# Will this change to a Trainium2 kernel pass its check?

The kernel runs 3 model parts in a row (fastc, vitl, phimoe) on the 8 cores of one Trainium2 chip. It is written with Tile and Bass and kept as a source tree under src/, which a build step joins into one file. The check builds it, runs it in the instruction-level simulator with the race detector on, and compares the outputs with a reference. The source before the change passes.

## The change

~~~diff
--- a/src/common/norms.py
+++ b/src/common/norms.py
@@ -42,44 +42,46 @@
     return list(range(tiles)) if alone else [k for j in range(half) for k in (half + j, j)]
 class Turner:
     def __init__(self, m, done, home, rows, p=None):
-        self.m, self.done, self.home, self.rows, self.p, self.free = m, done, home, rows, p or slice(0, 128), [None, None]
+        self.m, self.done, self.home, self.rows, self.p, self.free = m, done, home, rows, p or slice(0, 128), {}
         self.pitch = self.p.stop - self.p.start
-    def flip(self, src, tiles, xn=None):
+    def flip(self, src, tiles, xn=None, first=6):
         m, half, ticks = self.m, tiles // 2, []
         for i in range(2):
-            m.pe.wait(xn, self.free[i])
+            m.pe.wait(xn, self.free.get(first + i))
             for j in range(half):
-                to = m.arena.bank16(6 + i)[:, j * self.pitch : (j + 1) * self.pitch]
+                to = m.arena.bank16(first + i)[:, j * self.pitch : (j + 1) * self.pitch]
                 t = m.nc.tensor.transpose(to, src(i * half + j), m.const.ident[self.p, self.p])
             ticks.append(m.pe.did(t))
-        self.flipped = ticks
-        return ticks
-    def _bank(self, i, half):
-        return self.m.arena.bank16(6 + i)[:, 0 : half * self.pitch].rearrange("p (k t) -> p k t", t=self.pitch)
-    def plain(self, out, tiles, cols=None):
-        m, half, ticks, cols = self.m, tiles // 2, [], cols or slice(0, self.rows)
+        self.flipped = first, ticks
+        self.done.at(ticks[1], m.arena.pairs[first // 2])
+        return self.flipped
+    def _bank(self, b, half):
+        return self.m.arena.bank16(b)[:, 0 : half * self.pitch].rearrange("p (k t) -> p k t", t=self.pitch)
+    def _read(self, b, tick):
+        self.free[b] = tick
+        self.done.at(tick, self.m.arena.pairs[b // 2], self.home)
+    def plain(self, out, tiles, of=None):
+        m, half, ticks, (first, flipped) = self.m, tiles // 2, [], of or self.flipped
         for i, line in enumerate((m.act, m.dve)):
-            line.wait(self.flipped[i])
-            src, dst = self._bank(i, half)[:, :, cols], out[:, i * half : (i + 1) * half, :]
-            self.free[i] = line.did(m.nc.scalar.copy(out=dst, in_=src) if i == 0 else m.nc.vector.tensor_copy(out=dst, in_=src))
-            ticks += [self.free[i]] * half
-            self.done.at(self.free[i], m.arena.pairs[3], self.home)
+            line.wait(flipped[i])
+            src, dst = self._bank(first + i, half)[:, :, 0 : self.rows], out[:, i * half : (i + 1) * half, :]
+            t = line.did(m.nc.scalar.copy(out=dst, in_=src) if i == 0 else m.nc.vector.tensor_copy(out=dst, in_=src))
+            self._read(first + i, t)
+            ticks += [t] * half
         return ticks
     def scaled(self, out, tiles, gain, bias, func=ACT.Identity, alone=False):
-        m, half, ticks = self.m, tiles // 2, []
+        m, half, ticks, (first, flipped) = self.m, tiles // 2, [], self.flipped
         for i in range(2):
             by_act = i == 0 or alone or func != ACT.Identity
             line = m.act if by_act else m.dve
-            line.wait(self.flipped[i])
+            line.wait(flipped[i])
             for j in range(half):
-                k, src = i * half + j, self._bank(i, half)[:, j, 0 : self.rows]
+                k, src = i * half + j, self._bank(first + i, half)[:, j, 0 : self.rows]
                 if by_act:
                     t = m.nc.scalar.activation(out=out[:, k, :], in_=src, func=func, scale=gain(k), bias=bias(k))
                 else:
                     t = m.nc.vector.tensor_scalar(out[:, k, :], src, gain(k), bias(k), ALU.mult, ALU.add)
                 ticks.append(line.did(t))
-            self.free[i] = ticks[-1]
-            self.done.at(ticks[-1], m.arena.pairs[3], self.home)
-        self.done.at(self.flipped[1], m.arena.pairs[3])
+            self._read(first + i, ticks[-1])
         return ticks
 
--- a/src/fastc/attend.py
+++ b/src/fastc/attend.py
@@ -36,7 +36,7 @@
         m.pe.wait(rest, zero)
         a = Attention(m, 0.125, *items(m, f), f.rinv, m.const.tops)
         a.play(ORDER)
-        stay_warm(m, 8, a.pair_free[0])
+        stay_warm(m, 12, a.pair_free[0])
         m.act.did(nc.scalar.activation(out=f.rinv[:, 3:4], in_=m.const.half[0:ROWS, 0:1], func=m.fn.Silu))
         done.pe = [f.qT, f.kT, f.rest, f.V, m.const.tops, m.const.minus, m.const.ident, m.const.pick, *f.PT, *m.arena.pairs]
         done.act = [f.qT, f.rinv, m.const.half, *f.PT, *m.arena.pairs[2:]]
--- a/src/fastc/conv.py
+++ b/src/fastc/conv.py
@@ -4,21 +4,20 @@
 from src.common.norms import Turner, in_turn
 from src.common.warm import keep_warm, stay_warm
 from src.fastc.config import EPS, GROUPS, HALO, ROWS, TAPS, WINDOW
-def project(m, f, done, key, w, hT, order):
+def project(m, f, done, key, w, hT, order, bank):
     nc, pe, dve, made = m.nc, m.pe, m.dve, []
     for g in range(GROUPS):
-        add_row(m, m.arena.bank(4 + g)[0:ROWS, :], *f.row(key), ROWS)
+        add_row(m, m.arena.bank(bank + g)[0:ROWS, :], *f.row(key), ROWS)
     for g in range(GROUPS):
-        ps, ticks = m.arena.bank(4 + g)[0:ROWS, :], hT(g)
+        ps, ticks = m.arena.bank(bank + g)[0:ROWS, :], hT(g)
         for n, k in enumerate(order):
             pe.wait(ticks[k])
             last = nc.tensor.matmul(ps, lhsT=f.hT[:, g, k, :], rhs=w[:, k, :], start=False, stop=n == 3)
         made.append(pe.did(last))
     def add(g):
         dve.wait(made[g])
-        t = dve.did(nc.vector.tensor_tensor(f.x[:, g, :], m.arena.bank(4 + g)[0:ROWS, :], f.x[:, g, :], ALU.add))
-        if key == "b_pw2":
-            done.at(t, m.arena.pairs[2])
+        t = dve.did(nc.vector.tensor_tensor(f.x[:, g, :], m.arena.bank(bank + g)[0:ROWS, :], f.x[:, g, :], ALU.add))
+        done.at(t, m.arena.pairs[bank // 2])
         return f.x[:, g, :], t
     out = f.norm.norm_both(m, [lambda: add(0), lambda: add(1)], EPS)
     for g in range(GROUPS if key == "b_pw2" else 0):
@@ -55,16 +54,20 @@
         turner = Turner(m, done, f.hT, ROWS)
         for c in (slice(0, HALO), slice(HALO + WINDOW, 224)):
             zero = pool.did(nc.gpsimd.memset(f.u[:, :, c], 0.0))
+        mix_block = lambda g: lambda k: f.mix_got[:, g, 128 * k : 128 * k + 128]
+        mixT = {}
         def turned_mix(g):
-            turner.flip(lambda k: f.mix_got[:, g, 128 * k : 128 * k + 128], 4)
-            return turner.plain(f.hT[:, g, :, :], 4)
-        xn = project(m, f, done, "b_o", f.wo, turned_mix, in_turn(4))
+            if g == 0:
+                of = [turner.flip(mix_block(j), 4, first=first) for j, first in enumerate((6, 0))]
+                mixT.update((j, turner.plain(f.hT[:, j, :, :], 4, of[j])) for j in range(GROUPS))
+            return mixT[g]
+        xn = project(m, f, done, "b_o", f.wo, turned_mix, in_turn(4), 4)
         done.at(pe.now(), f.wo)
-        keep_warm(m, 7)
+        keep_warm(m, 6)
         hT = []
         for g in range(GROUPS):
             turner.flip(xn_block(g), 4, xn[g])
-            keep_warm(m, 3 if g else 6)
+            keep_warm(m, 2 if g else 6)
             hT.append(turner.scaled(f.hT[:, g, :, :], 4, lambda k: f.cols("g_c", k), lambda k: f.cols("b_c", k), alone=g == 0))
         made = gates = gated(m, f, hT)
         done.at(act.now(), f.gate, m.arena.pairs[0])
@@ -79,20 +82,18 @@
                     last = nc.tensor.matmul(ps, lhsT=f.u[:, t, c : c + 128], rhs=f.diag[:, t, j, :], start=j == 0, stop=j == TAPS - 1)
             conved.append((m.arena.bank(4 + g)[0:ROWS, :], pe.did(last)))
         xn = s.norm_both(m, [lambda: conved[0], lambda: conved[1]], EPS)
-        keep_warm(m, 4)
         def turned_dw(g):
             turner.flip(xn_block(g), 4, xn[g])
             keep_warm(m, 2, 3)
             return turner.scaled(f.hT[:, g, :, :], 4, lambda k: f.cols("g_dw", k), lambda k: f.cols("b_dw", k), ACT.Silu)
         done.at(pe.now(), f.u)
         done.at(gates, f.gate, f.u, m.arena.pairs[1])
-        pe.wait(xn[1])
-        project(m, f, done, "b_pw2", f.pw2, turned_dw, range(4))
+        project(m, f, done, "b_pw2", f.pw2, turned_dw, range(4), 0)
         done.at(pe.now(), f.hT)
-        stay_warm(m, 7)
+        stay_warm(m, 4)
         done.pe = [f.mix_got, m.const.ident, m.const.pick, f.rows, f.pw1, f.diag, f.pw2, *m.arena.pairs[0:3]]
         done.act = [f.late.cols]
-        done.dve = [f.x, *s.own(), f.late.cols, f.mask]
+        done.dve = [f.x, *s.own(), f.late.cols, f.mask, m.arena.pairs[2]]
         done.pool = [s.rstd, s.mv, m.const.half]
         done.at(zero, f.u)
 
~~~

## Review

The change makes Turner use banks chosen by its caller, moves the b_pw2 projection to banks 0 and 1, and drops a wait on xn[1]. What do lines 1 to 80 of src/fastc/conv.py say about the order of bank users and the waits around them?

~~~text
$ cat -n src/fastc/conv.py | sed -n '1,80p'
1	from src.common.consts import add_row
2	from src.common.engines import Banks, section
3	from src.common.names import ACT, ALU
4	from src.common.norms import Turner, in_turn
5	from src.common.warm import keep_warm, stay_warm
6	from src.fastc.config import EPS, GROUPS, HALO, ROWS, TAPS, WINDOW
7	def project(m, f, done, key, w, hT, order):
8	    nc, pe, dve, made = m.nc, m.pe, m.dve, []
9	    for g in range(GROUPS):
10	        add_row(m, m.arena.bank(4 + g)[0:ROWS, :], *f.row(key), ROWS)
11	    for g in range(GROUPS):
12	        ps, ticks = m.arena.bank(4 + g)[0:ROWS, :], hT(g)
13	        for n, k in enumerate(order):
14	            pe.wait(ticks[k])
15	            last = nc.tensor.matmul(ps, lhsT=f.hT[:, g, k, :], rhs=w[:, k, :], start=False, stop=n == 3)
16	        made.append(pe.did(last))
17	    def add(g):
18	        dve.wait(made[g])
19	        t = dve.did(nc.vector.tensor_tensor(f.x[:, g, :], m.arena.bank(4 + g)[0:ROWS, :], f.x[:, g, :], ALU.add))
20	        if key == "b_pw2":
21	            done.at(t, m.arena.pairs[2])
22	        return f.x[:, g, :], t
23	    out = f.norm.norm_both(m, [lambda: add(0), lambda: add(1)], EPS)
24	    for g in range(GROUPS if key == "b_pw2" else 0):
25	        done.at(out[g], f.norm.xn[g])
26	    return out
27	def gated(m, f, hT):
28	    nc, pe, act, dve = m.nc, m.pe, m.act, m.dve
29	    gates, values, (rows, at) = Banks(m, (0, 1)), Banks(m, (2, 3)), f.row("b_pw1")
30	    for t in range(4):
31	        b = [gates.take(), values.take()]
32	        ps = [m.arena.bank(i)[:, 0:WINDOW] for i in b]
33	        nc.tensor.matmul(ps[1], lhsT=rows[:, t * 128 : t * 128 + 128], rhs=m.const.pick[:, at, 0:WINDOW], start=True, stop=False)
34	        for j, c in ((0, 512 + t * 128), (1, t * 128)):
35	            out = ps[j].rearrange("p (g t) -> p g t", g=GROUPS)
36	            for n, k in enumerate(in_turn(4)):
37	                pe.wait(hT[0][k], hT[1][k])
38	                last = nc.tensor.matmul(out, lhsT=f.pw1[:, k, c : c + 128], rhs=f.hT[:, :, k, :], start=j == 0 and n == 0, stop=n == 3)
39	            ready = pe.did(last)
40	            if j == 0:
41	                act.wait(ready)
42	                gate = act.did(nc.scalar.activation(out=f.gate[:, t, :], in_=ps[0], func=ACT.Tanh, scale=0.5, bias=f.gate_bias(t)))
43	                gates.give(b[0], gate)
44	        dve.wait(ready, gate)
45	        made = dve.did(nc.vector.scalar_tensor_tensor(f.u[:, t, HALO : HALO + WINDOW], f.gate[:, t, :], 1.0, ps[1], ALU.add, ALU.mult))
46	        values.give(b[1], made)
47	    dve.wait(made)
48	    for side, c in ((0, HALO), (1, WINDOW)):
49	        made = dve.did(nc.vector.tensor_scalar(f.u[:, :, c : c + HALO], f.u[:, :, c : c + HALO], f.mask[:, side : side + 1], None, ALU.mult))
50	    return made
51	def conv(m, f):
52	    nc, pe, act, dve, pool, s = m.nc, m.pe, m.act, m.dve, m.pool, f.norm
53	    xn_block = lambda g: lambda k: s.xn[g][:, 128 * k : 128 * k + 128]
54	    with section(m, "conv") as done:
55	        turner = Turner(m, done, f.hT, ROWS)
56	        for c in (slice(0, HALO), slice(HALO + WINDOW, 224)):
57	            zero = pool.did(nc.gpsimd.memset(f.u[:, :, c], 0.0))
58	        def turned_mix(g):
59	            turner.flip(lambda k: f.mix_got[:, g, 128 * k : 128 * k + 128], 4)
60	            return turner.plain(f.hT[:, g, :, :], 4)
61	        xn = project(m, f, done, "b_o", f.wo, turned_mix, in_turn(4))
62	        done.at(pe.now(), f.wo)
63	        keep_warm(m, 7)
64	        hT = []
65	        for g in range(GROUPS):
66	            turner.flip(xn_block(g), 4, xn[g])
67	            keep_warm(m, 3 if g else 6)
68	            hT.append(turner.scaled(f.hT[:, g, :, :], 4, lambda k: f.cols("g_c", k), lambda k: f.cols("b_c", k), alone=g == 0))
69	        made = gates = gated(m, f, hT)
70	        done.at(act.now(), f.gate, m.arena.pairs[0])
71	        keep_warm(m, 2, 5)
72	        pe.wait(made, zero)
73	        conved = []
74	        for g in range(GROUPS):
75	            for t in range(4):
76	                ps = m.arena.bank(4 + g)[:, t * 128 : t * 128 + 128]
77	                for j in range(TAPS):
78	                    c = g * ROWS + j
79	                    last = nc.tensor.matmul(ps, lhsT=f.u[:, t, c : c + 128], rhs=f.diag[:, t, j, :], start=j == 0, stop=j == TAPS - 1)
80	            conved.append((m.arena.bank(4 + g)[0:ROWS, :], pe.did(last)))
~~~

Hazards named: the conv matmuls still accumulate in banks 4 and 5 while the b_pw2 rows now open banks 0 and 1; the mix turns reuse 0 and 1 at the section start; section-end tickets change. What do the last lines of conv.py declare at section end?

~~~text
$ cat -n src/fastc/conv.py | sed -n '80,110p'
80	            conved.append((m.arena.bank(4 + g)[0:ROWS, :], pe.did(last)))
81	        xn = s.norm_both(m, [lambda: conved[0], lambda: conved[1]], EPS)
82	        keep_warm(m, 4)
83	        def turned_dw(g):
84	            turner.flip(xn_block(g), 4, xn[g])
85	            keep_warm(m, 2, 3)
86	            return turner.scaled(f.hT[:, g, :, :], 4, lambda k: f.cols("g_dw", k), lambda k: f.cols("b_dw", k), ACT.Silu)
87	        done.at(pe.now(), f.u)
88	        done.at(gates, f.gate, f.u, m.arena.pairs[1])
89	        pe.wait(xn[1])
90	        project(m, f, done, "b_pw2", f.pw2, turned_dw, range(4))
91	        done.at(pe.now(), f.hT)
92	        stay_warm(m, 7)
93	        done.pe = [f.mix_got, m.const.ident, m.const.pick, f.rows, f.pw1, f.diag, f.pw2, *m.arena.pairs[0:3]]
94	        done.act = [f.late.cols]
95	        done.dve = [f.x, *s.own(), f.late.cols, f.mask]
96	        done.pool = [s.rstd, s.mv, m.const.half]
97	        done.at(zero, f.u)
~~~

Lines 93 to 97 of conv.py fill the section's done lists, engine by engine, and add the zero tick for f.u; section comes from src/common/engines.py. How do wait, did, now, at, section and Banks order accesses?

~~~text
$ cat -n src/common/engines.py | sed -n '1,55p'
1	from contextlib import contextmanager
2	class Line:
3	    def __init__(self, sem, engine):
4	        self.engine, self.sem, self.n, self.seen = engine, sem, 0, {}
5	    def did(self, ins):
6	        ins.then_inc(self.sem, 1)
7	        self.n += 1
8	        return self, self.n
9	    def wait(self, *ticks):
10	        for tick in ticks:
11	            if tick is None:
12	                continue
13	            line, n = tick
14	            if self.seen.get(line, 0) < n:
15	                self.engine.wait_ge(line.sem, n)
16	                self.seen[line] = n
17	    def now(self):
18	        return self, self.n
19	class Done:
20	    def __init__(self):
21	        self.pe, self.act, self.dve, self.pool, self.more = [], [], [], [], {}
22	    def at(self, tick, *tensors):
23	        line, n = tick
24	        self.more.setdefault((line.sem, n), []).extend(tensors)
25	@contextmanager
26	def section(m, name):
27	    lines = {"pe": m.pe, "act": m.act, "dve": m.dve, "pool": m.pool}
28	    for line in lines.values():
29	        line.n, line.seen = 0, {}
30	    done, table = Done(), {}
31	    with m.tc.tile_critical(name=name, done=table):
32	        yield done
33	        for key, line in lines.items():
34	            tensors = getattr(done, key)
35	            assert line.n > 0 or not tensors, (name, key)
36	            if line.n:
37	                table.setdefault((line.sem, line.n), []).extend(whole(t) for t in tensors)
38	        for key, tensors in done.more.items():
39	            table.setdefault(key, []).extend(whole(t) for t in tensors)
40	def whole(t):
41	    return t[(slice(None),) * len(t.shape)]
42	class Banks:
43	    def __init__(self, m, banks):
44	        self.m, self.banks, self.turn, self.free = m, banks, 0, {}
45	    def take(self):
46	        b = self.banks[self.turn % len(self.banks)]
47	        self.turn += 1
48	        self.m.pe.wait(self.free.get(b))
49	        return b
50	    def give(self, b, tick):
51	        self.free[b] = tick
~~~

Each section restarts its counts at zero, did increments by one, and Done.at records the tensors released by a tick; section hands that table to tile_critical. Where do docs/ describe tile_critical and its done argument?

~~~text
$ grep -rnE 'tile_critical|done=' docs
(library or docs, not printed)
~~~

What banks do idle matmuls write in src/common/warm.py, and with which wait?

~~~text
$ cat -n src/common/warm.py | sed -n '1,14p'
1	def idle_matmul(m, out):
2	    pick = m.const.pick[:, :, :].rearrange("p j c -> p (j c)")
3	    return m.nc.tensor.matmul(out, lhsT=m.const.ident[:, :], rhs=pick[:, 0:512], start=True, stop=True)
4	def stay_warm(m, n, free=None):
5	    m.pe.wait(free)
6	    keep_warm(m, n - 1)
7	    m.pe.did(idle_matmul(m, m.arena.bank(0)))
8	def keep_warm(m, n, bank=0):
9	    for _ in range(n):
10	        idle_matmul(m, m.arena.bank(bank))
~~~

stay_warm at warm.py lines 4 to 7 writes bank 0 and waits only for its free argument, which conv.py line 92 omits, so bank 0 of the moved b_pw2 sum is a new hazard. What does norm_both in src/common/norms.py do with its sources, and on which engines?

~~~text
$ cat -n src/common/norms.py | sed -n '1,80p'
1	from src.common.names import ACT, ALU, BF16, F32
2	class Norm:
3	    def __init__(self, m, name, rows, groups, width, first=0):
4	        self.rows, self.groups, self.width, self.p = rows, groups, width, slice(first, first + rows)
5	        self.parts = max(1, width // 512)
6	        at = m.arena.at
7	        self.stats = at(name + "_stats", [128, groups, self.parts, 6], F32)
8	        self.mv = at(name + "_mv", [128, groups, 2], F32)
9	        self.rstd = at(name + "_rstd", [128, groups], F32)
10	        self.xn = [at(f"{name}_xn{g}", [128, width], BF16) for g in range(groups)]
11	    def clear(self, m):
12	        return m.pool.did(m.nc.gpsimd.memset(self.mv[:, :, :], 1.0))
13	    def part(self, m, g, c, x, ready):
14	        m.dve.wait(ready)
15	        self.last = m.dve.did(m.nc.vector.bn_stats(out=self.stats[self.p, g, c, :], in_=x))
16	    def measure(self, m, g, eps):
17	        nc, dve, pool, p = m.nc, m.dve, m.pool, self.p
18	        dve.wait(self.last)
19	        dve.wait(dve.did(nc.vector.bn_aggr(out=self.mv[p, g, :], in_=self.stats[p, g, :, :])))
20	        pool.wait(dve.did(nc.vector.tensor_scalar(self.mv[p, g, 1:2], self.mv[p, g, 1:2], eps, None, ALU.add)))
21	        return pool.did(nc.gpsimd.tensor_tensor(self.rstd[:, g : g + 1], self.mv[:, g, 1:2], m.const.half[:, 0:1], ALU.pow))
22	    def rows_of(self, g):
23	        return self.mv[self.p, g, 0:1], self.rstd[self.p, g : g + 1]
24	    def apply(self, m, g, x, eps, root=None):
25	        m.dve.wait(root or self.measure(m, g, eps))
26	        return m.dve.did(m.nc.vector.tensor_scalar(self.xn[g][self.p, :], x, *self.rows_of(g), ALU.subtract, ALU.mult))
27	    def norm(self, m, g, x, eps, ready):
28	        self.part(m, g, 0, x, ready)
29	        return self.apply(m, g, x, eps)
30	    def norm_both(self, m, made, eps):
31	        x0, t = made[0]()
32	        self.part(m, 0, 0, x0, t)
33	        root = self.measure(m, 0, eps)
34	        x1, t1 = made[1]()
35	        first = self.apply(m, 0, x0, eps, root)
36	        self.part(m, 1, 0, x1, t1)
37	        return [first, self.apply(m, 1, x1, eps)]
38	    def own(self):
39	        return [self.stats, self.mv, self.rstd]
40	def in_turn(tiles, alone=False):
41	    half = tiles // 2
42	    return list(range(tiles)) if alone else [k for j in range(half) for k in (half + j, j)]
43	class Turner:
44	    def __init__(self, m, done, home, rows, p=None):
45	        self.m, self.done, self.home, self.rows, self.p, self.free = m, done, home, rows, p or slice(0, 128), [None, None]
46	        self.pitch = self.p.stop - self.p.start
47	    def flip(self, src, tiles, xn=None):
48	        m, half, ticks = self.m, tiles // 2, []
49	        for i in range(2):
50	            m.pe.wait(xn, self.free[i])
51	            for j in range(half):
52	                to = m.arena.bank16(6 + i)[:, j * self.pitch : (j + 1) * self.pitch]
53	                t = m.nc.tensor.transpose(to, src(i * half + j), m.const.ident[self.p, self.p])
54	            ticks.append(m.pe.did(t))
55	        self.flipped = ticks
56	        return ticks
57	    def _bank(self, i, half):
58	        return self.m.arena.bank16(6 + i)[:, 0 : half * self.pitch].rearrange("p (k t) -> p k t", t=self.pitch)
59	    def plain(self, out, tiles, cols=None):
60	        m, half, ticks, cols = self.m, tiles // 2, [], cols or slice(0, self.rows)
61	        for i, line in enumerate((m.act, m.dve)):
62	            line.wait(self.flipped[i])
63	            src, dst = self._bank(i, half)[:, :, cols], out[:, i * half : (i + 1) * half, :]
64	            self.free[i] = line.did(m.nc.scalar.copy(out=dst, in_=src) if i == 0 else m.nc.vector.tensor_copy(out=dst, in_=src))
65	            ticks += [self.free[i]] * half
66	            self.done.at(self.free[i], m.arena.pairs[3], self.home)
67	        return ticks
68	    def scaled(self, out, tiles, gain, bias, func=ACT.Identity, alone=False):
69	        m, half, ticks = self.m, tiles // 2, []
70	        for i in range(2):
71	            by_act = i == 0 or alone or func != ACT.Identity
72	            line = m.act if by_act else m.dve
73	            line.wait(self.flipped[i])
74	            for j in range(half):
75	                k, src = i * half + j, self._bank(i, half)[:, j, 0 : self.rows]
76	                if by_act:
77	                    t = m.nc.scalar.activation(out=out[:, k, :], in_=src, func=func, scale=gain(k), bias=bias(k))
78	                else:
79	                    t = m.nc.vector.tensor_scalar(out[:, k, :], src, gain(k), bias(k), ALU.mult, ALU.add)
80	                ticks.append(line.did(t))
~~~

norm_both runs its adds and bn_stats on DVE and tells PE nothing by itself, lines 13 to 37. Turner's interface changes shape (flipped becomes a pair, plain loses cols), so a caller elsewhere could break: which lines in src use Turner, flip, plain, scaled or flipped?

~~~text
$ grep -rnE 'Turner|\.flip|\.plain\(|\.scaled\(|flipped|turner|cols=|\._bank' src
src/vitl/project.py:4:from src.common.norms import Turner, in_turn
src/vitl/project.py:17:def add_mix(m, v, turner):
src/vitl/project.py:23:    turner.flip(lambda k: v.mix_got[:, k, :], 8)
src/vitl/project.py:24:    mixT = turner.plain(v.mixT[:, :, :], 8)
src/vitl/project.py:34:        turner = Turner(m, done, v.mixT, 128)
src/vitl/project.py:35:        add_mix(m, v, turner)
src/vitl/project.py:39:        turner.home = v.hT
src/vitl/project.py:40:        turner.flip(lambda k: s.xn[0][:, 128 * k : 128 * k + 128], 8, xn)
src/vitl/project.py:42:        ticks = turner.scaled(v.hT, 8, lambda k: v.cols("g_m", k), lambda k: v.cols("b_m", k))
src/common/norms.py:43:class Turner:
src/common/norms.py:55:        self.flipped = ticks
src/common/norms.py:59:    def plain(self, out, tiles, cols=None):
src/common/norms.py:62:            line.wait(self.flipped[i])
src/common/norms.py:63:            src, dst = self._bank(i, half)[:, :, cols], out[:, i * half : (i + 1) * half, :]
src/common/norms.py:73:            line.wait(self.flipped[i])
src/common/norms.py:75:                k, src = i * half + j, self._bank(i, half)[:, j, 0 : self.rows]
src/common/norms.py:83:        self.done.at(self.flipped[1], m.arena.pairs[3])
src/fastc/conv.py:4:from src.common.norms import Turner, in_turn
src/fastc/conv.py:55:        turner = Turner(m, done, f.hT, ROWS)
src/fastc/conv.py:59:            turner.flip(lambda k: f.mix_got[:, g, 128 * k : 128 * k + 128], 4)
src/fastc/conv.py:60:            return turner.plain(f.hT[:, g, :, :], 4)
src/fastc/conv.py:66:            turner.flip(xn_block(g), 4, xn[g])
src/fastc/conv.py:68:            hT.append(turner.scaled(f.hT[:, g, :, :], 4, lambda k: f.cols("g_c", k), lambda k: f.cols("b_c", k), alone=g == 0))
src/fastc/conv.py:84:            turner.flip(xn_block(g), 4, xn[g])
src/fastc/conv.py:86:            return turner.scaled(f.hT[:, g, :, :], 4, lambda k: f.cols("g_dw", k), lambda k: f.cols("b_dw", k), ACT.Silu)
src/fastc/ffn.py:4:from src.common.norms import Turner, in_turn
src/fastc/ffn.py:27:        turner, hT = Turner(m, done, f.hT, ROWS), []
src/fastc/ffn.py:29:            turner.flip(lambda k: s.xn[g][:, 128 * k : 128 * k + 128], 4)
src/fastc/ffn.py:32:            hT.append(turner.scaled(f.hT[:, g, :, :], 4, lambda k: f.cols("g_" + tag, k), lambda k: f.cols("b_" + tag, k), alone=g == 0))
src/fastc/qkv.py:5:from src.common.norms import Turner, in_turn
src/fastc/qkv.py:14:        turner, raw_in, rot_in, sent = Turner(m, done, f.hT, ROWS), {}, {}, {}
src/fastc/qkv.py:39:            turner.flip(lambda k: s.xn[g][:, 128 * k : 128 * k + 128], 4)
src/fastc/qkv.py:41:            hT = turner.scaled(f.hT[:, g, :, :], 4, lambda k: f.cols("g_a", k), lambda k: f.cols("b_a", k), alone=g == 0)
~~~

Callers in src/vitl/project.py, src/fastc/ffn.py and src/fastc/qkv.py pass nothing that was removed, so that hazard closes. The mix turns will write banks 0 and 1 at the start of the conv section, which comes after attend. Which readers of banks 0 and 1 does src/fastc/attend.py leave behind, and does its done table list them?

~~~text
$ cat -n src/fastc/attend.py | sed -n '1,60p'
1	from src.common.attention import Attention
2	from src.common.engines import section
3	from src.common.exchange import swap
4	from src.common.warm import keep_warm, stay_warm
5	from src.fastc.config import GROUPS, HALO, OWN, ROWS, WINDOW
6	from src.fastc.plan import ORDER, ROW_TILES
7	def items(m, f):
8	    maxes, exps, mixes = [], [], []
9	    for i in range(10):
10	        q = f.qT[:, HALO + 128 * i : HALO + 128 * i + 128]
11	        for c in range(2):
12	            keys = [(0, f.kT[:, 640 * c : 640 * c + 512]), (512, f.kT[:, 640 * c + 512 : 640 * c + 640])]
13	            maxes.append((q, keys, 640, i, f.part[:, i, c : c + 1], f.part[:, i, :] if c else None))
14	    rows = [(ts, f.qT[64:65, HALO + 128 * ts[0] : HALO + 128 * ts[-1] + 128]) for ts in ROW_TILES]
15	    tiles = [f.kT[:, OWN * r : OWN * r + 128] for r in range(8)] + [f.rest[:, j, :] for j in range(2)]
16	    for r in range(8):
17	        PT, q = f.PT[r % 2], f.qT[:, OWN * r : OWN * r + WINDOW]
18	        for first in (0, 3, 6, 9):
19	            ks = range(first, min(first + 3, 10))
20	            n = len(ks) * WINDOW
21	            exps.append((r, [(WINDOW * a, tiles[k], q) for a, k in enumerate(ks)], n, PT[:, WINDOW * first : WINDOW * first + n], r))
22	        for g in range(GROUPS):
23	            at = [WINDOW * k + ROWS * g for k in range(10)]
24	            pieces = [(PT[:, c : c + 128], f.V[:, k, 0:65]) for k, c in enumerate(at)]
25	            mixes.append((r, 65 * g, pieces, (ROWS, f.mix_send[:, r, :, :], GROUPS) if g else None))
26	    return maxes, rows, exps, mixes
27	def attend(m, f):
28	    nc, pool = m.nc, m.pool
29	    with section(m, "fc_attend") as done:
30	        by_core = f.kT[:, :].rearrange("p (r t) -> p r t", t=OWN)
31	        for j in range(2):
32	            rest = pool.did(nc.gpsimd.tensor_copy(out=f.rest[:, j, :].rearrange("p (r t) -> p r t", t=16), in_=by_core[:, :, 128 + 16 * j : 144 + 16 * j]))
33	        for PT in f.PT:
34	            zero = pool.did(nc.gpsimd.memset(PT[:, 10 * WINDOW :], 0.0))
35	        keep_warm(m, 13)
36	        m.pe.wait(rest, zero)
37	        a = Attention(m, 0.125, *items(m, f), f.rinv, m.const.tops)
38	        a.play(ORDER)
39	        stay_warm(m, 8, a.pair_free[0])
40	        m.act.did(nc.scalar.activation(out=f.rinv[:, 3:4], in_=m.const.half[0:ROWS, 0:1], func=m.fn.Silu))
41	        done.pe = [f.qT, f.kT, f.rest, f.V, m.const.tops, m.const.minus, m.const.ident, m.const.pick, *f.PT, *m.arena.pairs]
42	        done.act = [f.qT, f.rinv, m.const.half, *f.PT, *m.arena.pairs[2:]]
43	        done.dve = [f.part, m.const.tops, f.rinv, f.mix_send, m.arena.pairs[0], m.arena.pairs[1], m.arena.pairs[3]]
44	        done.pool = [f.kT, f.rest, *f.PT]
45	def to_owners(f):
46	    return swap(f.mix_got[0:ROWS, :, :].rearrange("p g (r c) -> p g r c", c=64), f.mix_send[:, :, :, :], "R p S g c -> S p g R c")
~~~

attend.py lines 41 to 43 release pairs[0] by PE and DVE. Where do docs/ say how the race detector judges an unordered PSUM write against a read?

~~~text
$ grep -rnE 'race detect|detect_race|race_detect|data race|races' docs
(library or docs, not printed)
~~~

The grep pointed to docs/trainium-docs/memories/02-psum.md lines 189 and 206. What exactly does that page say of unordered accesses by two engines to one PSUM bank?

~~~text
$ cat -n docs/trainium-docs/memories/02-psum.md | sed -n '183,210p'
(library or docs, not printed)
~~~

The grep for tile_critical pointed to docs/trainium-docs/programming-models/02-tile.md lines 118 to 160: which waits does Tile place at entry for a section with done?

~~~text
$ cat -n docs/trainium-docs/programming-models/02-tile.md | sed -n '116,165p'
(library or docs, not printed)
~~~

02-psum.md line 206 says two engines' unordered accesses to a bank and quadrant raise a conflict; by 02-tile.md line 153, for a section with done=, Tile holds a body instruction until earlier work on the tensors it touches is over, and makes code after the section wait, where it depends on what the body did with a listed tile, for the value listed for that tile (for all of them if it stands under several keys, line 147). The other open hazard is the entry of the conv section: which engine reads pairs 0 and 1 in src/common/attention.py, what sets pair_free, and which banks does ACT read there?

~~~text
$ cat -n src/common/attention.py | sed -n '1,75p'
1	from src.common.engines import Banks
2	from src.common.names import ACT, ALU, AXIS_X
3	from src.common.warm import idle_matmul
4	class Attention:
5	    def __init__(self, m, scale, maxes, rows, exps, mixes, rinv, tops):
6	        self.m, self.scale, self.rinv, self.tops, self.read = m, scale, rinv, tops, {}
7	        self.left = {"m": iter(maxes), "r": iter(rows), "e": iter(exps), "v": iter(mixes)}
8	        self.pair_free, self.turn, self.top, self.row, self.exp, self.mixed = [None, None], 0, {}, [], {}, {}
9	        self.ring, self.norm = Banks(m, (4, 5, 6)), None
10	    def play(self, order):
11	        emit = {"m": self.max, "r": self.minus, "e": self.weigh, "v": self.mix}
12	        for c in order.replace(" ", ""):
13	            self.warm = c == "M"
14	            emit[c.lower()](*next(self.left[c.lower()]))
15	        assert all(next(rest, None) is None for rest in self.left.values())
16	    def max(self, q, pieces, width, tile, part, parts):
17	        nc, pe, dve, p = self.m.nc, self.m.pe, self.m.dve, self.turn % 2
18	        self.turn += 1
19	        ps = self.m.arena.pairs[p][:, :, :].rearrange("p b c -> p (b c)")
20	        for _ in range(width // 320 * self.warm):
21	            idle_matmul(self.m, self.m.arena.bank(7))
22	        pe.wait(self.pair_free[p])
23	        for c, keys in pieces:
24	            last = nc.tensor.matmul(ps[:, c : c + keys.shape[1]], lhsT=q, rhs=keys, start=True, stop=True)
25	        dve.wait(pe.did(last))
26	        top = self.tops[:, tile % 4, 64:65]
27	        if part is None:
28	            dve.wait(self.read.get(tile - 4))
29	        t = self.pair_free[p] = dve.did(nc.vector.tensor_reduce(out=top if part is None else part, in_=ps[:, 0:width], axis=AXIS_X, op=ALU.max))
30	        if parts is not None:
31	            dve.wait(t, self.read.get(tile - 4))
32	            t = dve.did(nc.vector.tensor_reduce(out=top, in_=parts, axis=AXIS_X, op=ALU.max))
33	        self.top[tile] = t
34	    def minus(self, tiles, out):
35	        nc, pe, act = self.m.nc, self.m.pe, self.m.act
36	        b = self.ring.take()
37	        ps = self.m.arena.bank(b)[:, 0 : 128 * len(tiles)]
38	        for a, tile in enumerate(tiles):
39	            pe.wait(self.top[tile])
40	            last = nc.tensor.matmul(ps[:, 128 * a : 128 * a + 128], lhsT=self.tops[:, tile % 4, :], rhs=self.m.const.minus[:, :], start=True, stop=True)
41	        t = pe.did(last)
42	        self.read.update(dict.fromkeys(tiles, t))
43	        act.wait(t)
44	        self.row.append(act.did(nc.scalar.copy(out=out, in_=ps[64:65, :])))
45	        self.ring.give(b, self.row[-1])
46	    def weigh(self, window, pieces, width, out, row):
47	        nc, pe, act = self.m.nc, self.m.pe, self.m.act
48	        b = self.ring.take()
49	        ps = self.m.arena.bank(b)
50	        pe.wait(self.row[row])
51	        for c, keys, q in pieces:
52	            last = nc.tensor.matmul(ps[:, c : c + q.shape[1]], lhsT=keys, rhs=q, start=True, stop=True)
53	        act.wait(pe.did(last), self.mixed.get(window - 2))
54	        t = act.did(nc.scalar.activation(out=out, in_=ps[:, 0:width], func=ACT.Exp, scale=self.scale))
55	        self.exp[window] = t
56	        self.ring.give(b, t)
57	    def mix(self, window, column, pieces, end):
58	        nc, pe, dve = self.m.nc, self.m.pe, self.m.dve
59	        ps = self.m.arena.bank(7)
60	        pe.wait(self.exp[window], self.norm)
61	        for k, (weights, values) in enumerate(pieces):
62	            last = nc.tensor.matmul(ps[:, column : column + 65], lhsT=weights, rhs=values, start=k == 0, stop=k == len(pieces) - 1)
63	        t = self.mixed[window] = pe.did(last)
64	        if end:
65	            rows, send, groups = end
66	            got = ps[0:rows, 0 : groups * 65].rearrange("p (s c) -> p s c", c=65)
67	            rinv = self.rinv[0:rows, 0:groups].unsqueeze(2)
68	            dve.wait(t)
69	            dve.wait(dve.did(nc.vector.reciprocal(rinv, got[:, :, 64:65])))
70	            self.norm = dve.did(nc.vector.tensor_tensor(out=send, in0=got[:, :, 0:64], in1=rinv.to_broadcast([rows, groups, 64]), op=ALU.mult))
~~~

attention.py line 29 sets pair_free by DVE. Its lines 9, 44 and 54 put ACT in banks 4 to 6, and line 29 puts DVE on pairs 0 and 1, which attend.py lines 42 and 43 list, so the entry is closed. Does the check report the unordered idle writes to bank 0 against the DVE add?

## Verdict

1. The change turns the second mix block through banks 0 and 1, moves the b_pw2 sums from banks 4 and 5 to 0 and 1, and drops pe.wait(xn[1]).
2. Entry: attend.py lines 41 to 43 list pairs 0 for PE and DVE; 02-tile.md line 153 adds the waits. Closed.
3. Mix: the b_o matmuls wait for the copies' ticks (conv.py 14) before keep_warm writes bank 0 (63). Closed.
4. Bias rows in banks 0 and 1: conv.py line 72 waits for made, whose DVE work waited for the last gate on ACT (44). Closed. Banks 4 and 5, read by bn_stats and apply on DVE, are not reopened in this section, so the dropped wait is not needed; the new done.dve lists pairs[2].
5. Callers of Turner in vitl/project.py, ffn.py and qkv.py use kept arguments. Closed.
6. Fires: in the norm_both call of project, the DVE add of group 0 reads bank 0 after made[0] (conv.py 17 to 19). Then stay_warm (92) makes PE write idle products into bank 0 (warm.py 4 to 10), with free left None. After made[0], the wait calls of PE name xn[1] of the earlier norm, the turner's free ticks and the ACT ticks of the Silu turns (norms.py 71); none of these ticks comes after that add. Formerly the sums lay in banks 4 and 5, away from bank 0.
7. 02-psum.md line 206: unordered accesses by two engines to one bank and quadrant are reported; the add and the idle products both cover the first partitions of bank 0, so a race is the outcome.

Forecast: data race.

## The check

~~~text
tile_stack_fastc_vitl_phimoe.py: 39 modules, 1882 lines
E   concourse.bass_interp.WorkerRaceCondition: Worker process crashed during simulation: 1 (exit code 1), 2 (exit code 1), 3 (exit code 1), 4 (exit code 1), 5 (exit code 1), 6 (exit code 1), 7 (exit code 1), 8 (exit code 1)
E   Worker 1 raised bass_rust.PsumBankConflict: PSUM bank conflict (core 0): PE WRITE(banks01) and the earlier DVE READ(banks01) both use PSUM bank 0, partitions 0-31, and nothing orders them: the earlier instruction is DVE instruction #162 and engine PE is only synchronized with DVE instructions through #161. Two engines may not access one 2048-byte PSUM bank within the same 32-partition quadrant at the same time, reads included and whether or not their bytes overlap (here partitions 0-83 on DVE and 0-127 on PE): the bank is one single-ported RAM per partition and the hardware does not arbitrate. On trn2 the NEFF runs to completion and NRT reports TRAINIUM_NC_ERROR_TYPE_PSUM_COLLISION (NRT_EXEC_COMPLETED_WITH_ERR, code 1004), a colliding read can return corrupted data and a colliding Activation or DVE write is mostly dropped; measured for every pairing of a PE write, an Activation read or write and a DVE read or write in one block, clean across quadrants and across banks. Order the two with a semaphore wait, or put them on different banks. (neuron-cc's scheduler fences such pairs, i
E   Prior Instruction I-1846 : DVE TensorTensor wait:S[did_pe]>=141 out=[dt.float32@timed_kernel/fc_x_112_set:[[1024, 84], [1, 512]]] in=[dt.float32@banks01_set:[[1024, 84], [1, 512]], dt.float32@timed_kernel/fc_x_112_set:[[1024, 84], [1, 512]]] op=AluOpType.add  update:S[did_dve]++1 layer=timed_kernel
E   Current Instruction I-1869 :  PE Matmult out=[dt.float32@banks01_set:[[1024, 128], [1, 512]]] in=[dt.bfloat16@timed_kernel/pick_96_set:[[672, 128], [1, 512]], dt.bfloat16@timed_kernel/ident_94_set:[[128, 128], [1, 128]]] start_tensor_calc=True stop_tensor_calc=True tile_size=(128, 128) tile_position=(0, 0)  layer=timed_kernel
E   Prior READ AP: PhysicalAccessPattern(ap=[[1024, 84], [1, 512]], offset=0, dtype=dt.float32, dynamic_ap_info=None, memref='banks01', memsetref='banks01_set', shape_register=None, bass_ap=None)
E   Current WRITE AP: PhysicalAccessPattern(ap=[[1024, 128], [1, 512]], offset=0, dtype=dt.float32, dynamic_ap_info=None, memref='banks01', memsetref='banks01_set', shape_register=None, bass_ap=None)
E   Prior Instruction Traceback:
E     File "test_sim_stack_fastc_vitl_phimoe.py", line 1161, in test_tile_stack_fastc_vitl_phimoe
E       _rtest()
E     File "test_sim_stack_fastc_vitl_phimoe.py", line 867, in test_tile_stack_fastc_vitl_phimoe
E       _ret = tile_stack_fastc_vitl_phimoe_kernel(tc, ins, outs)
E     File "src/main.py:12, in tile_stack_fastc_vitl_phimoe_kernel
E       schedule__run(common_machine__Machine(tc, ins, outs))
E     File "src/schedule.py:102, in schedule__run
E       schedule__fastc(m, f, v, h, stream)
E     File "src/schedule.py:41, in schedule__fastc
E       fastc_conv__conv(m, f)
E     File "src/fastc/conv.py:91, in fastc_conv__conv
E       fastc_conv__project(m, f, done, "b_pw2", f.pw2, turned_dw, range(4), 0)
E     File "src/fastc/conv.py:22, in fastc_conv__project
E       out = f.norm.norm_both(m, [lambda: add(0), lambda: add(1)], fastc_config__EPS)
E     File "src/common/norms.py:31, in norm_both
E       x0, t = made[0]()
E     File "src/fastc/conv.py:22, in <lambda>
E       out = f.norm.norm_both(m, [lambda: add(0), lambda: add(1)], fastc_config__EPS)
E     File "src/fastc/conv.py:19, in add
E       t = dve.did(nc.vector.tensor_tensor(f.x[:, g, :], m.arena.bank(bank + g)[0:fastc_config__ROWS, :], f.x[:, g, :], common_names__ALU.add))
E   Current Instruction Traceback:
E     File "test_sim_stack_fastc_vitl_phimoe.py", line 1161, in test_tile_stack_fastc_vitl_phimoe
E       _rtest()
E     File "test_sim_stack_fastc_vitl_phimoe.py", line 867, in test_tile_stack_fastc_vitl_phimoe
E       _ret = tile_stack_fastc_vitl_phimoe_kernel(tc, ins, outs)
E     File "src/main.py:12, in tile_stack_fastc_vitl_phimoe_kernel
E       schedule__run(common_machine__Machine(tc, ins, outs))
E     File "src/schedule.py:102, in schedule__run
E       schedule__fastc(m, f, v, h, stream)
E     File "src/schedule.py:41, in schedule__fastc
E       fastc_conv__conv(m, f)
E     File "src/fastc/conv.py:93, in fastc_conv__conv
E       common_warm__stay_warm(m, 4)
...
E       common_warm__idle_matmul(m, m.arena.bank(bank))
E     File "src/common/warm.py:3, in common_warm__idle_matmul
E       return m.nc.tensor.matmul(out, lhsT=m.const.ident[:, :], rhs=pick[:, 0:512], start=True, stop=True)
E   (The other workers' errors are in this exception's `raised`, and on stderr.)
1 failed
~~~

## Finding the cause

The check answered yes: PE's idle write to bank 0 meets the DVE add's read, PE being synchronized with DVE only through instruction 161, while the add is 162. Do the changed lines of conv.py show bank 3 read by DVE last before a tick that PE waits for, and listed at the section's end?

~~~text
$ cat -n src/fastc/conv.py | sed -n '26,99p'
26	def gated(m, f, hT):
27	    nc, pe, act, dve = m.nc, m.pe, m.act, m.dve
28	    gates, values, (rows, at) = Banks(m, (0, 1)), Banks(m, (2, 3)), f.row("b_pw1")
29	    for t in range(4):
30	        b = [gates.take(), values.take()]
31	        ps = [m.arena.bank(i)[:, 0:WINDOW] for i in b]
32	        nc.tensor.matmul(ps[1], lhsT=rows[:, t * 128 : t * 128 + 128], rhs=m.const.pick[:, at, 0:WINDOW], start=True, stop=False)
33	        for j, c in ((0, 512 + t * 128), (1, t * 128)):
34	            out = ps[j].rearrange("p (g t) -> p g t", g=GROUPS)
35	            for n, k in enumerate(in_turn(4)):
36	                pe.wait(hT[0][k], hT[1][k])
37	                last = nc.tensor.matmul(out, lhsT=f.pw1[:, k, c : c + 128], rhs=f.hT[:, :, k, :], start=j == 0 and n == 0, stop=n == 3)
38	            ready = pe.did(last)
39	            if j == 0:
40	                act.wait(ready)
41	                gate = act.did(nc.scalar.activation(out=f.gate[:, t, :], in_=ps[0], func=ACT.Tanh, scale=0.5, bias=f.gate_bias(t)))
42	                gates.give(b[0], gate)
43	        dve.wait(ready, gate)
44	        made = dve.did(nc.vector.scalar_tensor_tensor(f.u[:, t, HALO : HALO + WINDOW], f.gate[:, t, :], 1.0, ps[1], ALU.add, ALU.mult))
45	        values.give(b[1], made)
46	    dve.wait(made)
47	    for side, c in ((0, HALO), (1, WINDOW)):
48	        made = dve.did(nc.vector.tensor_scalar(f.u[:, :, c : c + HALO], f.u[:, :, c : c + HALO], f.mask[:, side : side + 1], None, ALU.mult))
49	    return made
50	def conv(m, f):
51	    nc, pe, act, dve, pool, s = m.nc, m.pe, m.act, m.dve, m.pool, f.norm
52	    xn_block = lambda g: lambda k: s.xn[g][:, 128 * k : 128 * k + 128]
53	    with section(m, "conv") as done:
54	        turner = Turner(m, done, f.hT, ROWS)
55	        for c in (slice(0, HALO), slice(HALO + WINDOW, 224)):
56	            zero = pool.did(nc.gpsimd.memset(f.u[:, :, c], 0.0))
57	        mix_block = lambda g: lambda k: f.mix_got[:, g, 128 * k : 128 * k + 128]
58	        mixT = {}
59	        def turned_mix(g):
60	            if g == 0:
61	                of = [turner.flip(mix_block(j), 4, first=first) for j, first in enumerate((6, 0))]
62	                mixT.update((j, turner.plain(f.hT[:, j, :, :], 4, of[j])) for j in range(GROUPS))
63	            return mixT[g]
64	        xn = project(m, f, done, "b_o", f.wo, turned_mix, in_turn(4), 4)
65	        done.at(pe.now(), f.wo)
66	        keep_warm(m, 6)
67	        hT = []
68	        for g in range(GROUPS):
69	            turner.flip(xn_block(g), 4, xn[g])
70	            keep_warm(m, 2 if g else 6)
71	            hT.append(turner.scaled(f.hT[:, g, :, :], 4, lambda k: f.cols("g_c", k), lambda k: f.cols("b_c", k), alone=g == 0))
72	        made = gates = gated(m, f, hT)
73	        done.at(act.now(), f.gate, m.arena.pairs[0])
74	        keep_warm(m, 2, 5)
75	        pe.wait(made, zero)
76	        conved = []
77	        for g in range(GROUPS):
78	            for t in range(4):
79	                ps = m.arena.bank(4 + g)[:, t * 128 : t * 128 + 128]
80	                for j in range(TAPS):
81	                    c = g * ROWS + j
82	                    last = nc.tensor.matmul(ps, lhsT=f.u[:, t, c : c + 128], rhs=f.diag[:, t, j, :], start=j == 0, stop=j == TAPS - 1)
83	            conved.append((m.arena.bank(4 + g)[0:ROWS, :], pe.did(last)))
84	        xn = s.norm_both(m, [lambda: conved[0], lambda: conved[1]], EPS)
85	        def turned_dw(g):
86	            turner.flip(xn_block(g), 4, xn[g])
87	            keep_warm(m, 2, 3)
88	            return turner.scaled(f.hT[:, g, :, :], 4, lambda k: f.cols("g_dw", k), lambda k: f.cols("b_dw", k), ACT.Silu)
89	        done.at(pe.now(), f.u)
90	        done.at(gates, f.gate, f.u, m.arena.pairs[1])
91	        project(m, f, done, "b_pw2", f.pw2, turned_dw, range(4), 0)
92	        done.at(pe.now(), f.hT)
93	        stay_warm(m, 4)
94	        done.pe = [f.mix_got, m.const.ident, m.const.pick, f.rows, f.pw1, f.diag, f.pw2, *m.arena.pairs[0:3]]
95	        done.act = [f.late.cols]
96	        done.dve = [f.x, *s.own(), f.late.cols, f.mask, m.arena.pairs[2]]
97	        done.pool = [s.rstd, s.mv, m.const.half]
98	        done.at(zero, f.u)
~~~

The lines answer yes: values in banks 2 and 3 are read by DVE at conv.py line 44, PE waits for the later made at line 75, lines 90 and 94 list pairs[1], and line 87 already warms in bank 3. Does the check pass when the closing idle products go to bank 3?

The message names PE's write at src/common/warm.py line 3, from stay_warm, and the earlier DVE read of bank 0 by add in project, src/fastc/conv.py line 19. The change passes bank 0 to the b_pw2 project at line 91, so the sum of group 0 lies in bank 0. DVE instruction 162 reads it after made[0]; PE goes on with group 1, waiting for ACT ticks of the Silu turns, and then runs stay_warm at line 93, whose free argument is None and whose target is fixed to bank 0. PE is synchronized only through DVE instruction 161, so its writes and the read are unordered. Before the change the sums lay in banks 4 and 5. Bank 3 is idle there: its last DVE read precedes made, for which PE waits at line 75.

~~~diff
--- a/src/common/warm.py
+++ b/src/common/warm.py
@@ -1,10 +1,10 @@
 def idle_matmul(m, out):
     pick = m.const.pick[:, :, :].rearrange("p j c -> p (j c)")
     return m.nc.tensor.matmul(out, lhsT=m.const.ident[:, :], rhs=pick[:, 0:512], start=True, stop=True)
-def stay_warm(m, n, free=None):
+def stay_warm(m, n, free=None, bank=0):
     m.pe.wait(free)
-    keep_warm(m, n - 1)
-    m.pe.did(idle_matmul(m, m.arena.bank(0)))
+    keep_warm(m, n - 1, bank)
+    m.pe.did(idle_matmul(m, m.arena.bank(bank)))
 def keep_warm(m, n, bank=0):
     for _ in range(n):
         idle_matmul(m, m.arena.bank(bank))
--- a/src/fastc/conv.py
+++ b/src/fastc/conv.py
@@ -90,7 +90,7 @@
         done.at(gates, f.gate, f.u, m.arena.pairs[1])
         project(m, f, done, "b_pw2", f.pw2, turned_dw, range(4), 0)
         done.at(pe.now(), f.hT)
-        stay_warm(m, 4)
+        stay_warm(m, 4, bank=3)
         done.pe = [f.mix_got, m.const.ident, m.const.pick, f.rows, f.pw1, f.diag, f.pw2, *m.arena.pairs[0:3]]
         done.act = [f.late.cols]
         done.dve = [f.x, *s.own(), f.late.cols, f.mask, m.arena.pairs[2]]
~~~

The kernel likely passes: the closing idle products write bank 3, which no engine reads after the wait at conv.py line 75 in that section, PE's last tick still covers pairs[1], and the b_pw2 sums keep banks 0 and 1 with no added wait.

~~~text
tile_stack_fastc_vitl_phimoe.py: 39 modules, 1882 lines
Relative error of output 0 in the simulator: 3.694e-03
Relative error of output 1 in the simulator: 4.543e-03
Relative error of output 2 in the simulator: 5.692e-03
1 passed
~~~

The fix was run again with one part left out at a time (lines of the changed kernel):
- src/common/warm.py:4: needed; without it: E   NameError: name 'bank' is not defined
- src/common/warm.py:6: needed; without it: E   concourse.bass_interp.WorkerRaceCondition: Worker process crashed during simulation: 1 (exit code 1), 2 (exit code 1), 3 (exit code 1), 4 (exit code 1), 5 (exit code 1), 6 (exit code 1), 7 (exit c
- src/fastc/conv.py:93: needed; without it: E   concourse.bass_interp.WorkerRaceCondition: Worker process crashed during simulation: 1 (exit code 1), 2 (exit code 1), 3 (exit code 1), 4 (exit code 1), 5 (exit code 1), 6 (exit code 1), 7 (exit c

## Why

The change passes bank 0 to the b_pw2 project in src/fastc/conv.py, so the DVE add of group 0 reads its sum from bank 0. stay_warm at line 93 of the changed file, given no free tick, makes PE write idle products into the same bank (src/common/warm.py). The check raised PsumBankConflict on that pair: the add was DVE instruction 162, and PE was synchronized with DVE only through 161. With the closing products sent to bank 3 and the sums left in banks 0 and 1, the check passed; with warm.py line 6 or conv.py line 93 of that patch left out, it ended in WorkerRaceCondition. In these runs, conv's closing idle products, with no wait for the b_pw2 adds, failed in the bank that group 0's add read and held in a bank that neither add read.

Read before the verdict: src/fastc/conv.py:1-80, src/fastc/conv.py:80-110, src/common/engines.py:1-55, src/common/warm.py:1-14, src/common/norms.py:1-80, src/fastc/attend.py:1-60, docs/trainium-docs/memories/02-psum.md:183-210, docs/trainium-docs/programming-models/02-tile.md:116-165, src/common/attention.py:1-75.
